# Will this change to a Trainium2 kernel pass its check?

The kernel runs 3 model parts in a row (bertb, ebf, cerebras) on the 8 cores of one Trainium2 chip. It is written with Tile and Bass and kept as a source tree under src/, which a build step joins into one file. The check builds it, runs it in the instruction-level simulator with the race detector on, and compares the outputs with a reference. The source before the change passes.

## The change

~~~diff
--- a/src/common/exchange.py
+++ b/src/common/exchange.py
@@ -55,5 +55,5 @@
         if arm.logical % N_CORE == 0:
             for r in range(N_CORE):
                 k.nc.gpsimd.wait_ge(k.s.rx[f"probe{i}{r}"], engines(r))
-                k.nc.gpsimd.nop()
+                k.nc.gpsimd.nop().then_inc(k.s.first['probe_nop'], 1)
 
--- a/src/common/sems.py
+++ b/src/common/sems.py
@@ -15,7 +15,7 @@
     done: tuple
 ATT = ("sc", "mx", "nm", "rw", "rc", "st", "ex", "av", "mv")
 RX = ("mix0a", "mix0b", "mix0c", "key0", "key1", "val0", "val1", "hand", "seg2", "mix2a", "mix2b", "row2a", "row2b", "sum2a", "sum2b", "out0", "out1", "out2a", "out2b", "kv_free", "hand_free", "cer_free") + tuple(f"probe{i}{r}" for i in range(3) for r in range(8))
-FIRST = ("pid", "wk", "wq", "wv", "x0", "x1", "x2", "x3", "x4", "vec", "row", "rows0", "xpad", "own", "bcast", "bcast0", "pbpad", "row1", "row2", "vec2", "xs2", "ebf_bias0", "ebf_bias1", "probe_sent")
+FIRST = ("pid", "wk", "wq", "wv", "x0", "x1", "x2", "x3", "x4", "vec", "row", "rows0", "xpad", "own", "bcast", "bcast0", "pbpad", "row1", "row2", "vec2", "xs2", "ebf_bias0", "ebf_bias1", "probe_sent", "probe_nop")
 def alloc(tc):
     new = tc.alloc_semaphore
     return Sems(
--- a/src/schedule.py
+++ b/src/schedule.py
@@ -51,6 +51,7 @@
 def bertb(k, pid):
     nc, s, t = k.nc, k.s, k.t
     n = consts.emit(nc, s, Counts(), k.arena, t)
+    exchange.probe(k, 0)
     early = [u for u in k.u.values() if not u.after]
     stream.load(nc, s, early[:6])
     load.rows_sync(k)
@@ -62,13 +63,15 @@
     ebf_load.position_bias(k)
     n = project.frames(k, n)
     n = project.emit(k, n)
+    k.nc.gpsimd.wait_ge(s.pe, bertb_plan.PE_ATTEND)
+    exchange.probe(k, 1)
     n = project.half_of_b(k, n)
     n = attend_order.emit(k, n)
     n = ffn.pads(k, n)
     n = mix.send_segs(k, n)
     n = mix.send_rest(k, n)
     padded = n.pool
-    exchange.probe(k, 0)
+    exchange.probe(k, 2)
     n = ffn.zero_rows(k, n)
     load.late_sync(k)
     ebf_load.rows(k, n.pool)
@@ -129,7 +132,6 @@
     exchange.close(k, n, k.s.done[0])
     return n
 def cerebras(k, n, pid):
-    exchange.probe(k, 1)
     n = cer_load.masks(k, n)
     cer_load.residual(k, pid)
     n = cer_project.emit(k, n)
@@ -137,7 +139,6 @@
     n = cer_out.emit(k, n)
     n = cer_mlp.emit(k, n)
     exchange.collect(k, "out1", ebf_output.SENDS, k.s.done[1], k.dram["y1"])
-    exchange.probe(k, 2)
     for i in range(2):
         n = cer_mlp.total(k, n, i)
         cer_output.send(k, n, i)
~~~

## Review

The diff moves the three exchange.probe calls in src/schedule.py and adds a then_inc to the nop in src/common/exchange.py. What does exchange.probe send, read, wait on and increment, and on which engines, in the whole file around the hunk?

~~~text
$ cat -n src/common/exchange.py | sed -n '1,75p'
1	from concourse import replica_groups as groups
2	N_CORE = 8
3	ARRIVED = 16
4	def scatter(k, out, in_, sem, pattern):
5	    k.nc.gpsimd.remote_dma_broadcast_einops(out, in_, remote_sem=k.s.rx[sem], local_sem=k.s.tx, rearrange=pattern)
6	def gather(k, out, in_, sem, pattern, **sizes):
7	    k.nc.gpsimd.remote_dma_broadcast_einops(out, in_, remote_sem=k.s.rx[sem], local_sem=k.s.tx, repeat=pattern, sizes=sizes or None)
8	def grant(k, sem, pe=0, dve=0):
9	    if pe:
10	        k.nc.gpsimd.wait_ge(k.s.pe, pe)
11	    if dve:
12	        k.nc.gpsimd.wait_ge(k.s.dve, dve)
13	    k.nc.gpsimd.remote_sem_update_broadcast(remote_sem=k.s.rx[sem], local_sem=k.s.granted)
14	def granted(k, sem):
15	    k.nc.gpsimd.wait_ge(k.s.rx[sem], ARRIVED)
16	def arms(k):
17	    for arm in k.nc.gpsimd.switch_core_id(n=128):
18	        rank = arm.logical % N_CORE
19	        phys = groups.logical_to_physical_core_id(arm.logical - rank)
20	        to = type(arm.pa).from_phys(phys)
21	        mask = groups.get_dma_mask_from_physical(arm.pa.phys, phys)
22	        def send(out, in_, sem):
23	            k.nc.gpsimd.remote_dma(
24	                out_ap=out, in_ap=in_, remote_sem=k.s.rx[sem], local_sem=k.s.sent, pid=to.pnc, routing_id=to.rid, dma_engine_mask=mask
25	            )
26	        yield rank, send
27	def collect(k, sem, count, done, buffer):
28	    k.nc.gpsimd.clobber_nop([k.nc.gpsimd.lower_ap(buffer[:])])
29	    for arm in k.nc.gpsimd.switch_core_id(n=128):
30	        if arm.logical % N_CORE == 0:
31	            k.nc.gpsimd.wait_ge(k.s.rx[sem], count * sum(engines(r) for r in range(N_CORE)))
32	    k.nc.gpsimd.nop().then_inc(done, 1)
33	def close(k, n, done):
34	    for sem, count in ((k.s.pe, n.pe), (k.s.act, n.act), (k.s.dve, n.dve)):
35	        k.nc.gpsimd.wait_ge(sem, count)
36	    k.nc.gpsimd.nop().then_inc(done, 1)
37	def leave(k, broadcasts, sends):
38	    for arm in k.nc.gpsimd.switch_core_id(n=128):
39	        k.nc.gpsimd.wait_ge(k.s.sent, engines(arm.logical % N_CORE) * sends)
40	    k.nc.gpsimd.wait_ge(k.s.tx, ARRIVED * broadcasts)
41	    k.nc.gpsimd.wait_ge(k.s.granted, ARRIVED * 3)
42	def engines(rank):
43	    return 16 if rank < 4 else 8
44	def probe(k, i):
45	    for arm in k.nc.gpsimd.switch_core_id(n=128):
46	        rank = arm.logical % N_CORE
47	        phys = groups.logical_to_physical_core_id(arm.logical - rank)
48	        to = type(arm.pa).from_phys(phys)
49	        mask = groups.get_dma_mask_from_physical(arm.pa.phys, phys)
50	        k.nc.gpsimd.remote_dma(
51	            out_ap=k.t["par"][rank : rank + 1, 5 + i : 6 + i], in_ap=k.t["par"][0:1, 4:5], remote_sem=k.s.rx[f"probe{i}{rank}"], local_sem=k.s.first["probe_sent"], pid=to.pnc, routing_id=to.rid, dma_engine_mask=mask
52	        )
53	        k.nc.gpsimd.wait_ge(k.s.first["probe_sent"], engines(rank) * (i + 1))
54	    for arm in k.nc.gpsimd.switch_core_id(n=128):
55	        if arm.logical % N_CORE == 0:
56	            for r in range(N_CORE):
57	                k.nc.gpsimd.wait_ge(k.s.rx[f"probe{i}{r}"], engines(r))
58	                k.nc.gpsimd.nop()
~~~

The file shows that probe sends par[0:1, 4:5] to par[rank, 5+i] on the core of rank 0 by gpsimd, waits on probe_sent, and then has that core wait on each probe semaphore; the function has no wait for a writer of the source. Where is par allocated, written and read, and who else uses probe or probe_sent in src/?

~~~text
$ grep -rnE '\bpar\b|probe|probe_sent' src
src/ebf/norm_in.py:9:    norm.stats(nc, s, n.dve, n.pool, halves(x), t["stat"], LOC, 16, EPS, t["par"], shift=False)
src/ebf/hand.py:13:    norm.stats(nc, s, n.dve, n.pool, halves(x), t["stat"], m, 0, EPS, t["par"], shift=False)
src/ebf/mlp.py:11:    norm.stats(nc, s, n.dve, n.pool, x, t["stat"], OWN, 0, EPS, t["par"], shift=False)
src/ebf/merge.py:41:        nc.vector.tensor_scalar(t["pairT"][:, :, edge], t["pairT"][:, :, edge], t["par"][:, side : side + 1], None, ALU.mult).then_inc(s.dve, 1)
src/ebf/gate.py:52:    nc.gpsimd.tensor_tensor(t["var_g"][:, 1:2], t["var_g"][:, 0:1], t["par"][0:LOC, 4:5], ALU.pow).then_inc(s.pool, 1)
src/ebf/gate.py:75:        nc.vector.tensor_scalar(t["uT"][:, :, edge], t["uT"][:, :, edge], t["par"][:, side : side + 1], None, ALU.mult).then_inc(s.dve, 1)
src/schedule.py:71:    exchange.probe(k, 0)
src/schedule.py:132:    exchange.probe(k, 1)
src/schedule.py:140:    exchange.probe(k, 2)
src/common/norm.py:4:def stats(nc, s, dve, pool, x, stat, m, base, eps, par, shift=True):
src/common/norm.py:10:    rstd(nc, s, dve + 3, pool, stat, m, base, eps, par)
src/common/norm.py:13:def rstd(nc, s, dve, pool, stat, m, base, eps, par):
src/common/norm.py:18:    nc.gpsimd.tensor_tensor(col(RSTD), col(VAR), par[0:m, 4:5], ALU.pow).then_inc(s.pool, 1)
src/common/consts.py:13:            ("par", [128, 8], F32, 3840),
src/common/consts.py:26:    nc.vector.memset(t["par"][:, 4:5], -0.5).then_inc(s.dve, 1)
src/common/consts.py:34:    par, row, bit = t["par"], t["id_row"], t["bit"]
src/common/consts.py:44:    nc.vector.tensor_copy(par[:, 0:1], index[:, 1:2]).then_inc(s.dve, 1)
src/common/consts.py:45:    nc.vector.tensor_scalar(par[:, 1:2], index[:, 1:2], -1.0, 1.0, ALU.mult, ALU.add).then_inc(s.dve, 1)
src/common/consts.py:46:    nc.vector.tensor_scalar(par[:, 2:3], index[:, 0:1], 0.5, None, ALU.is_gt).then_inc(s.dve, 1)
src/common/consts.py:47:    nc.vector.tensor_scalar(par[:, 3:4], index[:, 0:1], 6.5, None, ALU.is_lt).then_inc(s.dve, 1)
src/common/exchange.py:44:def probe(k, i):
src/common/exchange.py:51:            out_ap=k.t["par"][rank : rank + 1, 5 + i : 6 + i], in_ap=k.t["par"][0:1, 4:5], remote_sem=k.s.rx[f"probe{i}{rank}"], local_sem=k.s.first["probe_sent"], pid=to.pnc, routing_id=to.rid, dma_engine_mask=mask
src/common/exchange.py:53:        k.nc.gpsimd.wait_ge(k.s.first["probe_sent"], engines(rank) * (i + 1))
src/common/exchange.py:57:                k.nc.gpsimd.wait_ge(k.s.rx[f"probe{i}{r}"], engines(r))
src/common/sems.py:17:RX = ("mix0a", "mix0b", "mix0c", "key0", "key1", "val0", "val1", "hand", "seg2", "mix2a", "mix2b", "row2a", "row2b", "sum2a", "sum2b", "out0", "out1", "out2a", "out2b", "kv_free", "hand_free", "cer_free") + tuple(f"probe{i}{r}" for i in range(3) for r in range(8))
src/common/sems.py:18:FIRST = ("pid", "wk", "wq", "wv", "x0", "x1", "x2", "x3", "x4", "vec", "row", "rows0", "xpad", "own", "bcast", "bcast0", "pbpad", "row1", "row2", "vec2", "xs2", "ebf_bias0", "ebf_bias1", "probe_sent")
src/cerebras/mlp.py:21:    norm.rstd(nc, s, dve + 1, pool, stat, 128, base, EPS, t["par"])
src/cerebras/project.py:32:    nc.vector.tensor_scalar(t["qb2"][:], t["qb_raw"][:, 0:128], t["par"][:, 1:2], None, ALU.mult).then_inc(s.dve, 1)
src/cerebras/project.py:34:    nc.vector.scalar_tensor_tensor(t["qb2"][:], t["qb_raw"][:, 128:256], t["par"][:, 0:1], t["qb2"][:], ALU.mult, ALU.add).then_inc(s.dve, 1)
src/cerebras/plan.py:14:FROM_BEFORE = ("ident", "ones", "vec", "par", "stat", "hand_all", "rows2", "bqk2")
src/cerebras/load.py:24:    nc, s, mask, par = k.nc, k.s, k.t["mask"], k.t["par"]
src/cerebras/load.py:32:    nc.vector.tensor_scalar(mask[:, 2, :], mask[:, 0, :], par[:, 1:2], None, ALU.mult).then_inc(s.dve, 1)
src/cerebras/load.py:34:    nc.vector.scalar_tensor_tensor(mask[:, 2, :], mask[:, 1, :], par[:, 0:1], mask[:, 2, :], ALU.mult, ALU.add).then_inc(s.dve, 1)
src/bertb/project.py:50:    mask = k.t["par"][0:rows, 0:1].bitcast(U32).unsqueeze(1).broadcast_to([rows, i, 64])
src/bertb/project.py:111:    nc, s, par = k.nc, k.s, k.t["par"]
src/bertb/project.py:120:        keep = par[0:64, 1 - half : 2 - half]
src/bertb/attend.py:92:        nc.vector.tensor_scalar(t["kept"][:, half, 0:nq], rinv, t["par"][0:64, 1 - half : 2 - half], None, ALU.mult).then_inc(s.dve, 1)
src/bertb/norms.py:14:    norm.rstd(nc, s, n.dve + 3, n.pool, stat, 64, 0, EPS, k.t["par"])
src/bertb/norms.py:27:    norm.stats(nc, s, n.dve, n.pool, x1, t["stat"], 120, 16, EPS, t["par"], shift=False)
src/bertb/norms.py:59:    norm.stats(nc, s, n.dve, n.pool, ps, t["stat"], 120, 16, EPS, t["par"], shift=False)
~~~

In which order does src/schedule.py, the file of the moved calls, issue its work around the old place of probe 0 and the new probe places?

~~~text
$ cat -n src/schedule.py | sed -n '1,80p'
1	from contextlib import ExitStack
2	from src.bertb import attend_order, ffn, load, mix, norms, output, project
3	from src.bertb import plan as bertb_plan
4	from src.cerebras import attend as cer_attend
5	from src.cerebras import fold
6	from src.cerebras import load as cer_load
7	from src.cerebras import mlp as cer_mlp
8	from src.cerebras import out as cer_out
9	from src.cerebras import output as cer_output
10	from src.cerebras import plan as cer_plan
11	from src.cerebras import project as cer_project
12	from src.common import arena as A
13	from src.common import consts, exchange, sems, stream, vec
14	from src.common.kernel import Kernel
15	from src.common.types import BF16, Counts
16	from src.ebf import attend as ebf_attend
17	from src.ebf import gate, hand, merge, mlp, norm_in, taps
18	from src.ebf import load as ebf_load
19	from src.ebf import output as ebf_output
20	from src.ebf import plan as ebf_plan
21	from src.ebf import project as ebf_project
22	def run(tc, ins, outs):
23	    nc = tc.nc
24	    with ExitStack() as stack:
25	        arena = A.Arena(nc, stack)
26	        t = consts.tensors(arena) | bertb_plan.tensors(arena) | ebf_plan.tensors(arena)
27	        early, late = t | cer_plan.early(arena), cer_plan.tensors(arena)
28	        t = early | late
29	        shapes = {"y0": [1280, 768], "y1": [768, 768], "y1_all": [256, 768], "xpad": [264, 768], "pbpad": [12, ebf_plan.PB]}
30	        dram = {name: nc.dram_tensor(f"{name}_rows", shape, BF16) for name, shape in shapes.items()}
31	        k = Kernel(nc, sems.alloc(tc), t, {}, arena, ins, dram)
32	        d0, d1 = k.s.done
33	        first = [x[:] for x in early.values()] + [arena.psum[:]] + [dram[x][:] for x in ("y1", "y1_all", "xpad", "pbpad")]
34	        with tc.tile_critical(name="bertb_ebf", done={(d0, 1): [dram["y0"][:]], (d0, 2): first}):
35	            first_loads(k)
36	            pid = nc.sync.partition_id()
37	            k.u.update(stream.place(arena, bertb_plan.units(ins) + ebf_plan.units(ins, dram["pbpad"], pid) + cer_plan.units(ins, pid)))
38	            first += [u.tensor[:] for u in k.u.values()]
39	            n = bertb(k, pid)
40	            n = ebf(k, n, pid)
41	        store(nc, tc, pid, [(outs[0][:, :], dram["y0"][:, :])])
42	        last = [x[:] for name, x in late.items() if name != "y2_all0"] + [t[name][:] for name in cer_plan.FROM_BEFORE]
43	        last += [u.tensor[:] for u in k.u.values() if u.name.startswith("cerebras")] + [arena.psum[:], dram["y1_all"][:]]
44	        with tc.tile_critical(name="cerebras", done={(d1, 1): [dram["y1"][:]], (d1, 2): [t["y2_all0"][:]], (d1, 3): last}):
45	            cerebras(k, n, pid)
46	        pairs = [(outs[2][128 * i : 128 * i + 128, :], t[f"y2_all{i}"][:]) for i in range(2)]
47	        store(nc, tc, pid, [(outs[1][:, :], dram["y1"][:, :])] + pairs)
48	def first_loads(k):
49	    consts.load_id(k.nc, k.s, k.t)
50	    load.first(k)
51	def bertb(k, pid):
52	    nc, s, t = k.nc, k.s, k.t
53	    n = consts.emit(nc, s, Counts(), k.arena, t)
54	    early = [u for u in k.u.values() if not u.after]
55	    stream.load(nc, s, early[:6])
56	    load.rows_sync(k)
57	    load.own_sync(k, pid)
58	    vec.load(nc, s, k.ins, t["vec_rows"])
59	    cer_load.columns(k, pid)
60	    load.own_last(k, pid)
61	    stream.load(nc, s, early[6:])
62	    ebf_load.position_bias(k)
63	    n = project.frames(k, n)
64	    n = project.emit(k, n)
65	    n = project.half_of_b(k, n)
66	    n = attend_order.emit(k, n)
67	    n = ffn.pads(k, n)
68	    n = mix.send_segs(k, n)
69	    n = mix.send_rest(k, n)
70	    padded = n.pool
71	    exchange.probe(k, 0)
72	    n = ffn.zero_rows(k, n)
73	    load.late_sync(k)
74	    ebf_load.rows(k, n.pool)
75	    ffn.residual(k)
76	    n = vec.transpose(nc, s, n, k.arena, t["vec_rows"], t["ident"], t["vec"], 4)
77	    n = ffn.project(k, n, padded)
78	    stream.load(nc, s, [u for u in k.u.values() if 0 < u.after <= ebf_plan.PE_PROJECT])
79	    projected = n.pe
80	    n = norms.norm_a(k, n)
~~~

The grep found one writer of the source column, the vector memset at src/common/consts.py:26; src/schedule.py:53 emits it just before the new place of probe 0. Which Pool instructions stand in consts.emit, and does any of them wait for that memset?

~~~text
$ cat -n src/common/consts.py | sed -n '1,60p'
1	from concourse import bass
2	from src.common import arena as A
3	from src.common.types import ALU, BF16, F32, U32
4	def tensors(arena):
5	    return A.table(
6	        arena, A.CONST, A.DIAG,
7	        [
8	            ("ident", [128, 128], BF16, 0),
9	            ("flip", [128, 128], BF16, 256),
10	            ("ones", [128, 512], BF16, 512),
11	            ("vec", [128, 384], F32, 1536),
12	            ("vec_rows", [128, 3, 128], BF16, 3072),
13	            ("par", [128, 8], F32, 3840),
14	            ("pid", [128, 1], U32, 3872),
15	            ("id_row", [128, 2], BF16, 3904),
16	            ("bit", [128, 1], U32, 3936),
17	            ("stat", [128, 32], F32, 3968),
18	        ],
19	    )
20	def load_id(nc, s, t):
21	    nc.sync.dma_start(out=t["pid"][0:1], in_=bass.AP(nc.partition_id_tensor, 0, [[1, 1], [1, 1]])).then_inc(s.first["pid"], 16)
22	def emit(nc, s, n, arena, t):
23	    nc.vector.memset(t["rows0"][:], 0.0).then_inc(s.dve, 1)
24	    nc.vector.memset(t["vec_rows"][:], 0.0).then_inc(s.dve, 1)
25	    nc.vector.memset(t["ones"][:], 1.0).then_inc(s.dve, 1)
26	    nc.vector.memset(t["par"][:, 4:5], -0.5).then_inc(s.dve, 1)
27	    nc.gpsimd.memset(t["ident"][:], 0.0).then_inc(s.pool, 1)
28	    nc.gpsimd.memset(t["flip"][:], 0.0).then_inc(s.pool, 1)
29	    nc.gpsimd.wait_ge(s.pool, n.pool + 2)
30	    for name, base, step, width in (("ident", 0, -1, 128), ("flip", -119, 1, 128)):
31	        nc.gpsimd.affine_select(
32	            out=t[name][:], in_=t[name][:], compare_op=ALU.not_equal, fill=1.0, base=base, pattern=[[step, width]], channel_multiplier=1
33	        ).then_inc(s.pool, 1)
34	    par, row, bit = t["par"], t["id_row"], t["bit"]
35	    nc.vector.wait_ge(s.first["pid"], 16)
36	    nc.vector.tensor_copy(row[0:1, 0:1], t["pid"][0:1]).then_inc(s.dve, 1)
37	    nc.vector.tensor_scalar(bit[0:1], t["pid"][0:1], 1, None, ALU.bitwise_and).then_inc(s.dve, 1)
38	    nc.vector.wait_ge(s.dve, n.dve + 6)
39	    nc.vector.tensor_copy(row[0:1, 1:2], bit[0:1]).then_inc(s.dve, 1)
40	    nc.tensor.wait_ge(s.dve, n.dve + 7)
41	    index = arena.bank(7, 128, 2)
42	    nc.tensor.matmul(index, t["ones"][0:1, 0:128], row[0:1, :], start=True, stop=True).then_inc(s.pe, 1)
43	    nc.vector.wait_ge(s.pe, n.pe + 1)
44	    nc.vector.tensor_copy(par[:, 0:1], index[:, 1:2]).then_inc(s.dve, 1)
45	    nc.vector.tensor_scalar(par[:, 1:2], index[:, 1:2], -1.0, 1.0, ALU.mult, ALU.add).then_inc(s.dve, 1)
46	    nc.vector.tensor_scalar(par[:, 2:3], index[:, 0:1], 0.5, None, ALU.is_gt).then_inc(s.dve, 1)
47	    nc.vector.tensor_scalar(par[:, 3:4], index[:, 0:1], 6.5, None, ALU.is_lt).then_inc(s.dve, 1)
48	    return n._replace(pe=n.pe + 1, pool=n.pool + 4, dve=n.dve + 11)
~~~

The printed lines show four Pool instructions and a wait on s.pool in consts.emit, none of them waits on s.dve for the memset of line 26; hazard one is this unordered read. Hazard two is the added Pool wait on PE_ATTEND before half_of_b. Which gpsimd work and waits stand in src/bertb/project.py?

~~~text
$ grep -rnE 'PE_ATTEND|PE_[A-Z_]+ *=|gpsimd|exchange\.(grant|granted|scatter|gather)|wait_ge\(s\.pool|^def ' src/bertb/project.py
3:from src.bertb.plan import B_KQV, PE_ATTEND
10:def frames(k, n):
12:    nc.gpsimd.wait_ge(s.pool, n.pool)
14:        nc.gpsimd.memset(t[name][64:128, :], 0.0).then_inc(s.pool, 1)
15:    nc.gpsimd.wait_ge(s.pool, n.pool + 4)
17:        nc.gpsimd.memset(t["vab"][:, :, head, HEAD:], 1.0).then_inc(s.pool, 1)
18:    nc.gpsimd.wait_ge(s.pool, n.pool + 6)
20:        nc.gpsimd.memset(t[name][64:65, :], 1.0).then_inc(s.pool, 1)
22:def emit(k, n):
45:    assert y.n.pe == PE_ATTEND
47:def select(k, y, w, arrived):
53:def biases(k, y, row):
63:def tile(k, y, tiles, i):
80:def chunk(k, y, tiles, c, j, weights=None):
97:def values(k, n, c, i):
110:def half_of_b(k, n):
112:    nc.gpsimd.wait_ge(s.pool, n.pool)
113:    nc.gpsimd.memset(k.t["qbn"][:, T:], 0.0).then_inc(s.pool, 1)
114:    nc.gpsimd.wait_ge(s.act, n.act)
115:    nc.gpsimd.wait_ge(s.pe, PE_ATTEND)
116:    nc.gpsimd.wait_ge(s.pool, n.pool + 1)
122:        nc.gpsimd.tensor_scalar(first, tokens[:, :, 32 * half : 32 * half + 32], keep, None, ALU.mult).then_inc(s.pool, 1)
124:        nc.gpsimd.tensor_scalar(segs, windows(k.t["qbn"], SEG0 - 4 + 20 * half, 20), keep, None, ALU.mult).then_inc(s.pool, 1)
125:    nc.gpsimd.wait_ge(s.pool, n.pool + 5)
126:    nc.gpsimd.tensor_tensor(halves[0], halves[0], halves[1], ALU.add).then_inc(s.pool, 1)
128:def windows(tensor, first, width):
~~~

The memory hazard stands as before: the Pool lines printed from consts.emit, probe and src/bertb/project.py show no wait on s.dve. Where in src/ is PE_ATTEND of the added line in src/schedule.py set, and which other PE counts does its plan file hold?

~~~text
$ grep -rnE 'PE_ATTEND|PE_[A-Z_]+ *=' src
src/ebf/plan.py:7:PE_NORM = before.PE_END
src/ebf/plan.py:8:PE_KEYS = PE_NORM + 2
src/ebf/plan.py:9:PE_GATE = PE_KEYS + 8
src/ebf/plan.py:10:PE_QUERIES = PE_GATE + 26
src/ebf/plan.py:11:PE_SCALE = PE_QUERIES + 6
src/ebf/plan.py:12:PE_ATTEND = PE_SCALE + 1
src/ebf/plan.py:13:PE_PROJECT = PE_ATTEND + 6
src/ebf/plan.py:14:PE_MERGE = PE_PROJECT + 9
src/ebf/plan.py:15:PE_NORM_M = PE_MERGE + 4
src/ebf/plan.py:16:PE_UP = PE_NORM_M + 3
src/ebf/plan.py:17:PE_DOWN = PE_UP + 12
src/ebf/plan.py:18:PE_HAND = PE_DOWN + 1
src/ebf/plan.py:19:PE_END = PE_HAND + 2
src/ebf/plan.py:70:        return Unit(f"ebf_bias{b}", [LOC, 6, D], parts[0:2], PE_ATTEND + 2 + 4 * b, parts[2])
src/cerebras/plan.py:7:PE_PROJECT = before.PE_END
src/cerebras/plan.py:8:PE_ATTEND = PE_PROJECT + 6
src/cerebras/plan.py:9:PE_OUT = PE_ATTEND + 9
src/cerebras/plan.py:10:PE_NORM = PE_OUT + 2
src/cerebras/plan.py:11:PE_SUM = PE_NORM + 24
src/cerebras/plan.py:12:PE_END = PE_SUM + 2
src/bertb/project.py:3:from src.bertb.plan import B_KQV, PE_ATTEND
src/bertb/project.py:45:    assert y.n.pe == PE_ATTEND
src/bertb/project.py:115:    nc.gpsimd.wait_ge(s.pe, PE_ATTEND)
src/bertb/plan.py:45:PE_PROJECT, PE_ATTEND, PE_VEC, PE_OUT, PE_NORM, PE_UP, PE_DOWN, PE_END = 1, 18, 21, 24, 26, 30, 54, 59
~~~

PE_ATTEND is 18 (src/bertb/plan.py:45), and src/bertb/project.py:115 has Pool wait on it too, after the qbn memset at line 113. Does any PE, ACT or DVE step before count 18 wait for a Pool count that only comes after the new wait, or for qbn?

~~~text
$ cat -n src/bertb/project.py | sed -n '10,89p'
10	def frames(k, n):
11	    nc, s, t = k.nc, k.s, k.t
12	    nc.gpsimd.wait_ge(s.pool, n.pool)
13	    for name in ("qa", "ka", "kb", "qb"):
14	        nc.gpsimd.memset(t[name][64:128, :], 0.0).then_inc(s.pool, 1)
15	    nc.gpsimd.wait_ge(s.pool, n.pool + 4)
16	    for head in range(2):
17	        nc.gpsimd.memset(t["vab"][:, :, head, HEAD:], 1.0).then_inc(s.pool, 1)
18	    nc.gpsimd.wait_ge(s.pool, n.pool + 6)
19	    for name in ("ka", "kb"):
20	        nc.gpsimd.memset(t[name][64:65, :], 1.0).then_inc(s.pool, 1)
21	    return n._replace(pool=n.pool + 8)
22	def emit(k, n):
23	    y = Tally(k, n)
24	    tables.load(k, tables.LOG_EXP)
25	    k.nc.tensor.wait_ge(k.s.pool, 4)
26	    warm(k, 6, 5)
27	    tiles = {}
28	    for i in range(4):
29	        tile(k, y, tiles, i)
30	    heads = {"row": select(k, y, k.t["rows0"][0:1, B_KQV : B_KQV + 576].rearrange("p (i c) -> p i c", i=3), ("row", 48))}
31	    heads["k"] = select(k, y, k.t["wkqv"][:, 0], ("wk", 32))
32	    columns = biases(k, y, heads["row"])
33	    heads["q"] = select(k, y, k.t["wkqv"][:, 1], ("wq", 32))
34	    for engine in (k.nc.scalar, k.nc.vector):
35	        y.wait(engine, columns)
36	    chunk(k, y, tiles, 0, 0, heads["k"])
37	    chunk(k, y, tiles, 0, 1, heads["q"])
38	    for i in range(4, 10):
39	        tile(k, y, tiles, i)
40	    chunk(k, y, tiles, 1, 0)
41	    select(k, y, k.t["wkqv"][:, 2], ("wv", 32))
42	    chunk(k, y, tiles, 1, 1)
43	    chunk(k, y, tiles, 2, 0)
44	    chunk(k, y, tiles, 2, 1)
45	    assert y.n.pe == PE_ATTEND
46	    return y.n
47	def select(k, y, w, arrived):
48	    rows, i, _ = w.shape
49	    k.nc.vector.wait_ge(k.s.first[arrived[0]], arrived[1])
50	    mask = k.t["par"][0:rows, 0:1].bitcast(U32).unsqueeze(1).broadcast_to([rows, i, 64])
51	    y.wait(k.nc.vector, ("dve", y.n.dve))
52	    return y.up("dve", k.nc.vector.copy_predicated(w[:, :, 0:64], mask, w[:, :, 128:192]))
53	def biases(k, y, row):
54	    nc, t = k.nc, k.t
55	    y.wait(nc.tensor, row)
56	    for j in range(2):
57	        op = nc.tensor.matmul(
58	            k.arena.bank(7, 128, 1, j), t["rows0"][:, B_KQV + 192 * j : B_KQV + 192 * j + 128], t["ones"][:, 0:1], start=True, stop=True
59	        )
60	    y.wait(nc.vector, y.up("pe", op))
61	    y.up("dve", nc.vector.tensor_copy(t["bkq"][:, 0:2], k.arena.bank(7, 128, 2)))
62	    return y.up("dve", nc.vector.tensor_scalar(t["bkq"][:, 2:3], k.arena.bank(7, 128, 1, 1), 0.125, None, ALU.mult))
63	def tile(k, y, tiles, i):
64	    nc, t = k.nc, k.t
65	    bank = i % 4
66	    nc.tensor.wait_ge(k.s.first[f"x{i // 2}"], 16)
67	    if i >= 4:
68	        y.wait(nc.tensor, tiles[i - 4])
69	    for c in range(6):
70	        op = nc.tensor.transpose(k.arena.bank16(bank, 128, 128, 128 * c), t["xs"][:, i, 128 * c : 128 * c + 128], t["ident"][:])
71	    there = y.up("pe", op)
72	    src = k.arena.bank16(bank, 128, 768).rearrange("p (c q) -> p c q", c=6)
73	    dst = t["xT"][:, :, 128 * i : 128 * i + 128]
74	    if i in ON_ACT:
75	        y.wait(nc.scalar, there)
76	        tiles[i] = y.up("act", nc.scalar.copy(dst, src))
77	    else:
78	        y.wait(nc.vector, there)
79	        tiles[i] = y.up("dve", nc.vector.tensor_copy(dst, src))
80	def chunk(k, y, tiles, c, j, weights=None):
81	    nc, t = k.nc, k.t
82	    lo, size = CHUNKS[c]
83	    g = 2 * c + j
84	    y.wait(nc.tensor, *[tiles[i] for i in range(lo // 128, (lo + size) // 128)], *([weights] if weights else []))
85	    if g >= 4:
86	        y.wait(nc.tensor, *tiles["out"][g - 4])
87	    ps = k.arena.bank(4 + g % 4, 128, size)
88	    there = y.up("pe", accumulate(nc, ps, [(t["wkqv"][:, j, i, 0:128], t["xT"][:, i, lo : lo + size]) for i in range(6)]))
89	    y.wait(nc.vector, there)
~~~

Whether the read of par by probe 0 is ordered depends on the Pool waits issued before it: which gpsimd work does load.first, imported in src/schedule.py, issue?

~~~text
$ grep -rnE 'gpsimd\.(wait_ge|dma|sem|nop|remote)|exchange\.(grant|granted|scatter|gather|arms)|def ' src/bertb/load.py
4:def first(k):
12:def load(k, engine, half, names):
23:def rows_sync(k):
29:def late_sync(k):
36:def own_sync(k, pid):
44:def own_last(k, pid):
~~~

The diff adds the name probe_nop to FIRST in src/common/sems.py. How are the semaphores of FIRST and RX allocated there, so that a new one adds a count of its own, and does the file clear any of them?

~~~text
$ cat -n src/common/sems.py | sed -n '1,40p'
1	from typing import NamedTuple
2	N_LOAD = 8
3	class Sems(NamedTuple):
4	    pe: object
5	    act: object
6	    dve: object
7	    pool: object
8	    load: tuple
9	    first: dict
10	    att: dict
11	    rx: dict
12	    tx: object
13	    sent: object
14	    granted: object
15	    done: tuple
16	ATT = ("sc", "mx", "nm", "rw", "rc", "st", "ex", "av", "mv")
17	RX = ("mix0a", "mix0b", "mix0c", "key0", "key1", "val0", "val1", "hand", "seg2", "mix2a", "mix2b", "row2a", "row2b", "sum2a", "sum2b", "out0", "out1", "out2a", "out2b", "kv_free", "hand_free", "cer_free") + tuple(f"probe{i}{r}" for i in range(3) for r in range(8))
18	FIRST = ("pid", "wk", "wq", "wv", "x0", "x1", "x2", "x3", "x4", "vec", "row", "rows0", "xpad", "own", "bcast", "bcast0", "pbpad", "row1", "row2", "vec2", "xs2", "ebf_bias0", "ebf_bias1", "probe_sent")
19	def alloc(tc):
20	    new = tc.alloc_semaphore
21	    return Sems(
22	        pe=new("pe"),
23	        act=new("act"),
24	        dve=new("dve"),
25	        pool=new("pool"),
26	        load=tuple(new(f"load{i}") for i in range(N_LOAD)),
27	        first={k: new(f"first_{k}") for k in FIRST},
28	        att={k: new(f"att_{k}") for k in ATT},
29	        rx={k: new(f"rx_{k}") for k in RX},
30	        tx=new("tx"),
31	        sent=new("sent"),
32	        granted=new("granted"),
33	        done=(new("done0"), new("done1")),
34	    )
~~~

Lines 22 to 89 of src/bertb/project.py show PE waiting on Pool count 4 and on load, ACT and DVE counts; frames gives eight more Pool counts ahead of the new wait. Does load.py issue loads or waits on Pool, before or after the two new probe places, that Pool or PE may wait for?

~~~text
$ cat -n src/bertb/load.py | sed -n '1,60p'
1	from concourse import bass
2	from src.bertb.config import D, SEG0, SEGS, WIN
3	from src.bertb.plan import B_DOWN, B_O, PE_OUT
4	def first(k):
5	    load(k, k.nc.sync, 0, ("x1", "wk"))
6	    load(k, k.nc.scalar, 1, ("x0", "wk", "wq", "x2", "wv"))
7	    k.nc.sync.wait_ge(k.s.dve, 1)
8	    for i, name in enumerate("kqv"):
9	        b = bass.AP(k.ins[f"bertb_b_{name}"], 0, [[192, 1], [1, 192]])
10	        k.nc.sync.dma_start(out=k.t["rows0"][0:1, 192 * i : 192 * i + 192], in_=b).then_inc(k.s.first["row"], 16)
11	    load(k, k.nc.sync, 0, ("wq", "x3", "x4", "wv"))
12	def load(k, engine, half, names):
13	    tiles = k.ins["bertb_x"][:, :].rearrange("(t p) d -> p t d", p=128)
14	    for name in names:
15	        if name[0] == "x":
16	            part = slice(2 * int(name[1]), 2 * int(name[1]) + 2)
17	            out, src = k.t["xs"][:, part, :], tiles[:, part, :]
18	        else:
19	            part = slice(3 * half, 3 * half + 3)
20	            w = k.ins[f"bertb_w_{name[1]}"][:, :].rearrange("(k p) n -> p k n", p=128)
21	            out, src = k.t["wkqv"][:, "kqv".index(name[1]), part], w[:, part]
22	        engine.dma_start(out=out, in_=src).then_inc(k.s.first[name], 16)
23	def rows_sync(k):
24	    nc, s = k.nc, k.s
25	    for col, name in ((B_O, "bertb_b_o"), (B_DOWN, "bertb_b_down")):
26	        nc.sync.dma_start(out=k.t["rows0"][0:1, col : col + D], in_=bass.AP(k.ins[name], 0, [[D, 1], [1, D]])).then_inc(s.first["rows0"], 16)
27	    for i, name in enumerate(("bertb_g_m", "bertb_b_m")):
28	        nc.sync.dma_start(out=k.t["gm_bm"][:, i, :], in_=bass.AP(k.ins[name], 0, [[0, 120], [1, D]])).then_inc(s.first["bcast"], 16)
29	def late_sync(k):
30	    nc, s = k.nc, k.s
31	    nc.sync.wait_ge(s.pe, PE_OUT)
32	    for i, name in enumerate(("bertb_g_m", "bertb_b_m")):
33	        for b in range(2):
34	            src = bass.AP(k.ins[name], 384 * b, [[0, 64], [1, 384]])
35	            nc.sync.dma_start(out=k.t["gm_bm0"][64 * b : 64 * b + 64, i, :], in_=src).then_inc(s.first["bcast0"], 16)
36	def own_sync(k, pid):
37	    nc, s, x, own, pad = k.nc, k.s, k.ins["bertb_x"], k.t["own"], k.dram["xpad"]
38	    last = SEG0 + 256 * (SEGS - 1) - 4
39	    nc.sync.dma_start(out=pad[0:260, :], in_=x[last : last + 260, :]).then_inc(s.first["xpad"], 16)
40	    nc.sync.dma_start(out=pad[260:264, :], in_=x[0:4, :]).then_inc(s.first["xpad"], 16)
41	    nc.sync.dma_start(out=own[0:64, 0, :], in_=x[bass.ds(pid * 64, 64), :]).then_inc(s.first["own"], 16)
42	    for g in range(2):
43	        nc.sync.dma_start(out=own[WIN * g : WIN * g + WIN, 1, :], in_=x[bass.ds(pid * 32 + (SEG0 + 256 * g - 4), WIN), :]).then_inc(s.first["own"], 16)
44	def own_last(k, pid):
45	    k.nc.sync.wait_ge(k.s.first["xpad"], 32)
46	    k.nc.sync.dma_start(out=k.t["own"][2 * WIN : 3 * WIN, 1, :], in_=k.dram["xpad"][bass.ds(pid * 32, WIN), :]).then_inc(k.s.first["own"], 16)
~~~

The listing of load.py's functions did not show Pool work. Hazard one turns on the detector: does it record the local source read of a remote_dma, and how does the library treat that read in the simulator or the race checks?

~~~text
$ grep -rnE 'def remote_dma\b|remote_dma\(|race_detect|uninit' lib/concourse
(library or docs, not printed)
~~~

load.py issues its loads on sync and on the scalar queue; the library grep listed 123 hits, such as the detector wiring in bass_interp.py, and did not show how a remote_dma read is recorded. Do the pages in docs/ say whether remote DMA source reads are checked, or whether a core-id switch orders engines?

~~~text
$ grep -rnE 'remote_dma|[Rr]ace detector|switch_core_id|data race|uninitiali[sz]ed' docs
(library or docs, not printed)
~~~

The documentation lines in docs/ say that remote_dma is triggered on Pool and moved by SDMA engines; they did not show whether the detector records the source read or whether the core-id switch orders engines. What does the check of the changed kernel report?

## Verdict

1. The change moves probe 0 to directly after consts.emit, probe 1 before half_of_b behind a Pool wait on PE_ATTEND, probe 2 to after mix.send_rest, and adds then_inc to the nop.
2. Source: probe reads par[0:1, 4:5] through a remote_dma (exchange.py:50-52). The writer is the vector memset at consts.py:26, which increments s.dve. consts.py:27-33 has Pool wait on s.pool alone, and exchange.py:44-53 has no s.dve or s.pe wait before the read. The first Pool wait on s.pe is the one added before probe 1, after the read. Before the change, half_of_b had Pool wait on PE_ATTEND (project.py:115) ahead of probe 0; PE work waits on s.dve 7 (consts.py:40), which covers the memset. Nothing read covers it now.
3. Deadlock: PE waits on s.pool 4 (project.py:25), met by consts.py:27-33. Loads in load.py are on sync and scalar. project.py:115 already had this wait; before it stood the qbn memset. The rest of chunk (after line 89) and values were not read, so a wait on that memset is open but unlikely.
4. Semaphores: probe_nop gets its own allocation (sems.py:27), and the grep showed no waiter. Order 0, 1, 2 keeps the probe_sent thresholds.
5. Destinations are columns 5 to 7; the grep showed no reader by that name.
6. Open: whether the detector reports the pair as a race or the read as unwritten. The memset likely runs early, so a data race weighs most.

Forecast: data race.

## The check

~~~text
tile_stack_bertb_ebf_cerebras.py: 49 modules, 2214 lines
E   concourse.bass_interp.WorkerRaceCondition: Worker process crashed during simulation: 1 (exit code 1), 2 (exit code 1), 3 (exit code 1), 4 (exit code 1), 5 (exit code 1), 6 (exit code 1), 7 (exit code 1), 8 (exit code 1)
E   Worker 1 raised bass_rust.RaceCondition: Single-core race (core 0)
E   READ(timed_kernel/par_99) without proper synchronization with prior op WRITE(timed_kernel/par_99) which is DVE instruction #4, but this READ is only synchronized with DVE instructions through #0. The current op is SDMA packets on hostgen queue block 1 (after this core's REBASE #1) engines 0,1,2,3,4,5,6,7,8,9,10,11,12,13,14,15 (#0 on engine 0).
E   Prior Instruction I-256 : DVE Memset out=[dt.float32@timed_kernel/par_99_set+4:[[8, 128], [1, 1]]] mode=Const constant=3204448256  update:S[dve]++1 layer=timed_kernel
E   Current Instruction I-292 :  PL RemoteDMAHostgenTriggerAnt out=[dt.float32@timed_kernel/par_99_set+5:[[8, 1], [1, 1]]] in=[dt.float32@timed_kernel/par_99_set+4:[[8, 1], [1, 1]]] local_sem_update=SyncUpdate(sync_type='semaphore', id=136, ant_name='first_probe_sent', update_mode='sem-add-imm', update_value=16, update_reg=None) dma_engine_masks=[65535] alu_ops=[0] n_srcs=[1] n_dsts=[1] dst_core_ids=[4] dst_routing_ids=[0] dst_write_sems=[169] dst_write_sem_names=['rx_probe00'] src_core_ids=[256] src_read_sems=[256] src_read_sem_names=['']  layer=timed_kernel
E   Prior WRITE AP: PhysicalAccessPattern(ap=[[8, 128], [1, 1]], offset=4, dtype=dt.float32, dynamic_ap_info=None, memref='timed_kernel/par_99', memsetref='timed_kernel/par_99_set', shape_register=None, bass_ap=None)
E   Current READ AP: PhysicalAccessPattern(ap=[[8, 1], [1, 1]], offset=4, dtype=dt.float32, dynamic_ap_info=None, memref='timed_kernel/par_99', memsetref='timed_kernel/par_99_set', shape_register=None, bass_ap=None)
E   Shadow view of prior WRITE:13
E   Shadow view of current READ:37
E   Prior Instruction Traceback:
E     File "test_sim_stack_bertb_ebf_cerebras.py", line 1161, in test_tile_stack_bertb_ebf_cerebras
E       _rtest()
E     File "test_sim_stack_bertb_ebf_cerebras.py", line 867, in test_tile_stack_bertb_ebf_cerebras
E       _ret = tile_stack_bertb_ebf_cerebras_kernel(tc, ins, outs)
E     File "src/main.py:15, in tile_stack_bertb_ebf_cerebras_kernel
E       schedule__run(tc, ins, outs)
E     File "src/schedule.py:39, in schedule__run
E       n = schedule__bertb(k, pid)
E     File "src/schedule.py:53, in schedule__bertb
E       n = common_consts__emit(nc, s, common_types__Counts(), k.arena, t)
E     File "src/common/consts.py:26, in common_consts__emit
E       nc.vector.memset(t["par"][:, 4:5], -0.5).then_inc(s.dve, 1)
E   Current Instruction Traceback:
E     File "test_sim_stack_bertb_ebf_cerebras.py", line 1161, in test_tile_stack_bertb_ebf_cerebras
E       _rtest()
E     File "test_sim_stack_bertb_ebf_cerebras.py", line 867, in test_tile_stack_bertb_ebf_cerebras
E       _ret = tile_stack_bertb_ebf_cerebras_kernel(tc, ins, outs)
E     File "src/main.py:15, in tile_stack_bertb_ebf_cerebras_kernel
E       schedule__run(tc, ins, outs)
E     File "src/schedule.py:39, in schedule__run
E       n = schedule__bertb(k, pid)
E     File "src/schedule.py:54, in schedule__bertb
E       common_exchange__probe(k, 0)
E     File "src/common/exchange.py:50, in common_exchange__probe
E       k.nc.gpsimd.remote_dma(
E   caused by RuntimeError: in instruction I-292: OpDebugInfo(OpDebugInfoData { op_name: None, tensorizer_id: None, filename: Some("tile_stack_bertb_ebf_cerebras.py"), lineno: Some(784), bass_funcname: Some("common_exchange__probe"), kernel_name: Some("test_tile_stack_bertb_ebf_cerebras:timed_kernel"), 
E   (The other workers' errors are in this exception's `raised`, and on stderr.)
1 failed
~~~

## Finding the cause

The output answers the question: the detector reports the SDMA read of par by probe 0 against DVE instruction 4, the memset at src/common/consts.py:26. One part stayed open in the review: do the remaining lines of chunk and values in src/bertb/project.py make an engine wait on a Pool count after the new PE_ATTEND wait?

~~~text
$ cat -n src/bertb/project.py | sed -n '86,130p'
86	        y.wait(nc.tensor, *tiles["out"][g - 4])
87	    ps = k.arena.bank(4 + g % 4, 128, size)
88	    there = y.up("pe", accumulate(nc, ps, [(t["wkqv"][:, j, i, 0:128], t["xT"][:, i, lo : lo + size]) for i in range(6)]))
89	    y.wait(nc.vector, there)
90	    y.wait(nc.scalar, there)
91	    bias, a, b = t["bkq"], (t["ka"], t["qa"])[j][0:64, lo : lo + size], (t["kb"], t["qbn"])[j][0:64, lo : lo + size]
92	    second = (0.125, ALU.mult) if j else (None, ALU.bypass)
93	    out = [y.up("dve", nc.vector.tensor_scalar(a, ps[0:64], bias[0:64, j : j + 1], second[0], ALU.add, second[1]))]
94	    scale = 0.125 if j else 1.0
95	    out.append(y.up("act", nc.scalar.activation(out=b, in_=ps[64:128], func=ACT.Identity, bias=bias[64:128, 2 * j : 2 * j + 1], scale=scale)))
96	    tiles.setdefault("out", []).append(out)
97	def values(k, n, c, i):
98	    nc, s, t = k.nc, k.s, k.t
99	    lo, size = CHUNKS[c]
100	    tiles = size // 128
101	    free = (s.act, n.act + 1) if c == 2 and i == 0 else None
102	    ps, first = k.arena.bank(4 + c % 2, 128, 128, 128 * i), lo + 128 * i
103	    accumulate(nc, ps, [(t["xT"][:, j, first : first + 128], t["wkqv"][:, 2, j, 0:128]) for j in range(6)], stop=False, after=free)
104	    op = accumulate(nc, ps, [(t["ones"][:, 0:128], t["rows0"][:, B_KQV + 384 : B_KQV + 512])], start=False)
105	    if i == tiles - 1:
106	        op.then_inc(s.pe, 1)
107	        nc.scalar.wait_ge(s.pe, n.pe + c + 1)
108	        v = k.arena.bank(4 + c % 2, 128, size).rearrange("p (i h c) -> p i h c", i=tiles, h=2)
109	        nc.scalar.copy(t["vab"][:, 4 * c : 4 * c + tiles, :, 0:HEAD], v).then_inc(s.act, 1)
110	def half_of_b(k, n):
111	    nc, s, par = k.nc, k.s, k.t["par"]
112	    nc.gpsimd.wait_ge(s.pool, n.pool)
113	    nc.gpsimd.memset(k.t["qbn"][:, T:], 0.0).then_inc(s.pool, 1)
114	    nc.gpsimd.wait_ge(s.act, n.act)
115	    nc.gpsimd.wait_ge(s.pe, PE_ATTEND)
116	    nc.gpsimd.wait_ge(s.pool, n.pool + 1)
117	    tokens = k.t["qbn"][:, 0:SEG0].rearrange("p (r q) -> p r q", r=8)
118	    halves = k.t["qb"][0:64, :], k.t["send"][0:64].rearrange("p r q -> p (r q)")[:, 0 : 8 * HALF]
119	    for half, out in enumerate(halves):
120	        keep = par[0:64, 1 - half : 2 - half]
121	        first = out[:, 0:256].rearrange("p (r q) -> p r q", r=8)
122	        nc.gpsimd.tensor_scalar(first, tokens[:, :, 32 * half : 32 * half + 32], keep, None, ALU.mult).then_inc(s.pool, 1)
123	        segs = out[:, 256:].rearrange("p (w q) -> p w q", w=24)
124	        nc.gpsimd.tensor_scalar(segs, windows(k.t["qbn"], SEG0 - 4 + 20 * half, 20), keep, None, ALU.mult).then_inc(s.pool, 1)
125	    nc.gpsimd.wait_ge(s.pool, n.pool + 5)
126	    nc.gpsimd.tensor_tensor(halves[0], halves[0], halves[1], ALU.add).then_inc(s.pool, 1)
127	    return n._replace(pool=n.pool + 6)
128	def windows(tensor, first, width):
129	    rows, cols = tensor.shape
130	    return bass.AP(tensor, first, [[cols, rows], [32, 24], [1, width]])
~~~

The lines of chunk and values show no wait on a Pool count, so no wait there depends on work behind the added PE_ATTEND wait. The race has its writer at src/common/consts.py:26, the fourth increment of s.dve in emit. Does one Pool wait on that count before probe 0 let the kernel pass?

The message names an SDMA read of par at column 4, triggered on Pool by src/common/exchange.py:50, against DVE instruction #4, the memset at src/common/consts.py:26; the read is synchronized with DVE only through #0. The change inserts exchange.probe(k, 0) directly after consts.emit, at src/schedule.py:54. In consts.py Pool waits on s.pool alone (line 29), and probe has no wait on s.dve before it sends. Before the change, half_of_b ran ahead of probe 0 and had Pool wait on PE_ATTEND (src/bertb/project.py:115), a PE count behind the wait of PE on s.dve at consts.py:40. The memset is the fourth of the four DVE instructions at consts.py:23-26, each of which adds 1 to s.dve, so a Pool wait for 4 orders the read after it.

~~~diff
--- a/src/schedule.py
+++ b/src/schedule.py
@@ -51,6 +51,7 @@
 def bertb(k, pid):
     nc, s, t = k.nc, k.s, k.t
     n = consts.emit(nc, s, Counts(), k.arena, t)
+    nc.gpsimd.wait_ge(s.dve, 4)
     exchange.probe(k, 0)
     early = [u for u in k.u.values() if not u.after]
     stream.load(nc, s, early[:6])
~~~

The race on par should be gone, because the read of column 4 now follows the fourth DVE increment. The kernel likely passes with all three probes at their new, earlier places. The wait needs four memsets that wait on nothing, so a deadlock from it is unlikely.

~~~text
tile_stack_bertb_ebf_cerebras.py: 49 modules, 2215 lines
Relative error of output 0 in the simulator: 3.541e-03
Relative error of output 1 in the simulator: 5.658e-03
Relative error of output 2 in the simulator: 6.468e-03
1 passed
~~~

## Why

The change puts exchange.probe(k, 0) directly after consts.emit in src/schedule.py. Its remote_dma, triggered on Pool, reads par column 4, which the vector memset at src/common/consts.py:26 writes. In consts.emit Pool waits on s.pool alone, and probe waits on no s.dve count before sending. The check raised RaceCondition for this pair, with the read synchronized with DVE only through #0. Adding one Pool wait for s.dve to reach 4 before probe 0, with the rest of the change kept, made the check pass, which isolates the missing order.

In these runs, probe 0's read of par failed with no Pool wait covering the memset, and held behind half_of_b's Pool wait on PE_ATTEND before the change, or behind the wait for s.dve 4 in the version that passed.

Read before the verdict: src/common/exchange.py:1-75, src/schedule.py:1-80, src/common/consts.py:1-60, src/bertb/project.py:10-89, src/common/sems.py:1-40, src/bertb/load.py:1-60.
